# Will this change to a Trainium2 kernel pass its check?

The kernel runs 3 model parts in a row (fnetl, yuan, dsdec) on the 8 cores of one Trainium2 chip. It is written with Tile and Bass and kept as a source tree under src/, which a build step joins into one file. The check builds it, runs it in the instruction-level simulator with the race detector on, and compares the outputs with a reference. The source before the change passes.

## The change

~~~diff
--- a/src/common/arena.py
+++ b/src/common/arena.py
@@ -18,13 +18,13 @@
     def __init__(self, stages):
         self.stages = {s: i for i, s in enumerate(stages)}
         self.buffers, self.parts = {}, {}
-    def add(self, name, shape, first, last, dtype=BF16, parts=1):
+    def add(self, name, shape, first, last, dtype=BF16, parts=1, axis=1):
         assert name not in self.parts, name
         self.parts[name] = parts
         shape = list(shape)
         if parts > 1:
-            assert shape[1] % parts == 0
-            shape[1] //= parts
+            assert shape[axis] % parts == 0
+            shape[axis] //= parts
         for i in range(parts):
             one = f"{name}.{i}" if parts > 1 else name
             born = first[i] if isinstance(first, tuple) else first
@@ -56,6 +56,10 @@
             return self[name][:, k]
         per = self.plan.buffers[f"{name}.0"].shape[1]
         return self[f"{name}.{k // per}"][:, k % per]
+    def block(self, name, k, b, m):
+        width = self.plan.buffers[f"{name}.0"].shape[2]
+        lo = 256 * b % width + m
+        return self[f"{name}.{256 * b // width}"][:, k, lo : lo + 255 : 2]
     def bank(self, shape, dtype=F32, name="bank"):
         n = 1
         for s in shape[1:]:
--- a/src/common/places.py
+++ b/src/common/places.py
@@ -1,31 +1,33 @@
 PLACES = {
-    "d_rope": 0, "d_pdiag": 0, "d_mix": 0, "d_h4": 0, "d_part": 0, "y_rot": 256, "d_gc": 256, "vec_raw": 512,
-    "y_cos": 512, "d_x4": 768, "d_rope_vec": 1152, "y_wg.3": 1280, "d_hid": 2304, "y_tail": 2304, "d_y": 2304,
-    "y_rows": 6400, "d_yT": 6400, "f_all0": 6784, "y_hsend": 6784, "y_sta": 6784, "d_sq": 6784, "y_mixa": 7040,
-    "y_sqa": 7296, "d_wuv": 7552, "y_rsend": 9600, "y_wd.3": 9600, "f_cen": 10880, "f_w_up.1": 11904, "y_q": 13696,
-    "y_hid": 13696, "f_y": 14976, "f_sin_d.2": 16000, "f_hid": 16000, "y_res": 17536, "d_h": 17536, "d_wg.2": 17536,
-    "d_qn": 18304, "d_krraw": 18304, "d_krrow": 18368, "d_qr": 18432, "d_wuk": 18816, "y_pa": 18816, "y_stb": 19584,
-    "f_x.3": 20096, "y_pta": 20864, "d_wukT": 20864, "y_sin": 21120, "y_sin_rows": 22144, "d_rope_rows": 22400,
-    "y_mask": 22656, "y_cos_rest": 22912, "y_cos_rows": 23040, "y_xa": 23040, "y_wg.2": 23296, "ident": 28800,
-    "y_wu.1": 29056, "ones": 34560, "f_all1": 34816, "y_n": 34816, "y_mallb": 34816, "d_wo.1": 34816,
-    "y_partb": 34816, "f_part0": 36864, "d_wo.0": 38912, "f_x.4": 39936, "y_twice": 39936, "f_sin_t": 41984,
-    "d_lat.0": 43008, "f_cos_d.1": 43264, "d_wd.1": 44288, "f_mixed": 47360, "y_recvb": 48384, "f_cos_t": 49920,
-    "f_w_up.0": 51200, "y_xallb": 51200, "f_w_down.0": 55296, "d_pall": 57856, "y_wg.0": 59392, "f_cos_d.2": 64896,
-    "y_wd.0": 64896, "y_hall": 68992, "d_wq.1": 68992, "d_wg.0": 68992, "f_xT1": 74112, "d_newT": 74496,
-    "d_opart": 74496, "d_krT": 74560, "y_sin_rest": 74752, "d_turn": 74880, "d_qsend": 75136, "d_ctx": 75264,
-    "vec": 75712, "f_x.0": 75904, "y_stallb": 75904, "y_xb": 76928, "onesf": 77952, "f_w_down.1": 78464, "d_x": 78464,
-    "y_wd.2": 79232, "f_xT0": 82560, "power": 83328, "y_wk.0": 83392, "y_wd.4": 83392, "f_g_b": 87488,
-    "y_wd.1": 87488, "f_res": 89536, "vec_rows": 90944, "d_ctxall": 91584, "y_wu.2": 91968, "f_sin_d.3": 97472,
-    "f_part1": 97472, "parts_in": 97472, "f_x.1": 101568, "d_ql": 103616, "y_stalla": 104384, "y_wg.1": 104640,
-    "d_which": 110144, "y_wu.3": 110208, "y_wu.0": 115712, "f_cos_d.3": 121216, "d_lat.2": 121216, "d_wd.3": 121216,
-    "f_cos_d.0": 125312, "d_wd.0": 125312, "d_pnew": 129408, "f_x.2": 129600, "y_xalla": 129600, "y_wv.1": 131648,
-    "y_ptb": 131648, "y_h2a": 131648, "y_sqb": 131648, "d_rotT": 131648, "d_wu.1": 131648, "y_mixb": 133696,
-    "f_own": 135744, "y_v": 135744, "vec_blocks": 137792, "y_wq.1": 137984, "y_wd.5": 137984, "y_wo.1": 142080,
-    "d_latT.2": 142080, "d_wu.2": 142080, "y_wq.0": 146176, "d_pT": 147584, "d_wd.2": 147584, "d_qrp": 150272,
-    "d_new": 150464, "f_sin_d.1": 151488, "d_lat.1": 151488, "d_wd.5": 151680, "f_n": 155584, "f_sin_d.0": 157632,
-    "d_rotn": 159680, "d_wg.1": 159680, "f_recv1": 162752, "y_h": 162752, "d_wkv": 162752, "d_latT.1": 165184,
-    "d_wu.0": 165184, "y_wo.0": 168000, "d_wu.3": 170688, "f_recv0": 172096, "y_k": 172096, "d_latT.0": 173376,
-    "d_wd.4": 176192, "y_wk.1": 177344, "y_resin": 181440, "d_wq.0": 181568, "d_wg.3": 181568, "y_wv.0": 182720,
-    "f_turned": 186816, "d_qrecv": 187712, "y_malla": 188288, "d_p": 188288, "f_b_b": 188416,
+    "f_cos_d.0": 0, "d_lat.0": 0, "d_mix": 0, "d_pall": 0, "f_cos_d.1": 4096, "d_wd.0": 6144, "y_tail": 6144,
+    "d_y": 6144, "f_cos_d.2": 8192, "d_lat.1": 8192, "y_rows": 10240, "d_yT": 10240, "f_cos_d.3": 12288,
+    "d_wd.1": 12288, "f_sin_d.0": 16384, "d_lat.2": 16384, "d_wd.2": 18432, "f_sin_d.1": 20480, "f_recv0": 24576,
+    "y_xallb": 24576, "y_partb0": 24576, "y_partb1": 29312, "f_g_b": 29824, "f_xT0": 31872, "y_cos_rows": 32512,
+    "y_wg.0": 32768, "y_recvb0": 34048, "y_wg.1": 38272, "y_recvb1": 38784, "d_x4": 43520, "y_wg.2": 43776,
+    "d_h4": 45056, "d_part": 45056, "d_hid": 45824, "y_wg.3": 49280, "y_wu.0": 54784, "y_wu.1": 60288,
+    "y_wu.2": 65792, "y_wu.3": 71296, "f_recv1": 76800, "y_wd.0": 76800, "f_w_down.0": 82048, "f_cen": 82048,
+    "y_wd.1": 82944, "f_b_b": 86144, "f_xT1": 88192, "y_sin_rows": 88832, "y_hall": 89088, "y_wd.2": 89088,
+    "y_wq.0": 94208, "y_wd.3": 95232, "f_w_down.1": 98304, "y_n": 98304, "y_hsend": 100352, "parts_in": 101376,
+    "f_w_up.0": 102400, "f_part0": 102400, "vec_rows": 106496, "d_turn": 107008, "d_rope_rows": 107264,
+    "y_wq.1": 107520, "y_ptb": 107520, "d_latT.0": 107520, "d_pT": 107520, "d_wd.3": 107520, "d_pdiag": 109056,
+    "y_pta": 109568, "y_sqa": 109568, "y_wk.0": 111616, "d_wu.0": 113664, "f_w_up.1": 115712, "f_part1": 115712,
+    "y_mallb": 115712, "d_latT.1": 115712, "d_wu.1": 119168, "f_sin_d.2": 119808, "y_twice": 119808, "y_wo.0": 123904,
+    "d_latT.2": 123904, "d_wu.2": 124672, "y_wo.1": 128000, "d_opart": 130176, "d_ctx": 130944, "y_wk.1": 132096,
+    "d_wq.0": 132096, "d_wg.0": 132096, "y_wv.0": 136192, "d_wg.1": 137600, "d_wq.1": 138240, "y_wv.1": 140288,
+    "d_krrow": 143104, "d_newT": 143232, "d_krT": 143296, "d_krraw": 143360, "f_all0": 144384, "f_y": 144384,
+    "y_hid": 144384, "y_v": 146432, "d_rotn": 148224, "d_wg.2": 148224, "f_all1": 149504, "y_h": 151296,
+    "d_wkv": 151296, "d_wukT": 153728, "d_wg.3": 153728, "f_sin_d.3": 154624, "f_hid": 154624, "y_mixa": 155776,
+    "d_h": 155776, "y_sta": 156032, "y_malla": 156416, "d_qn": 156544, "d_qr": 156672, "d_wuk": 158464,
+    "y_pa": 158464, "f_cos_t": 158720, "y_sqb": 159232, "d_rotT": 159232, "d_wu.3": 159232, "y_cos_rest": 160000,
+    "y_sin_rest": 160128, "vec_raw": 160256, "d_rope_vec": 160384, "f_res": 160512, "y_res": 160512, "y_mixb": 161792,
+    "y_resin": 161920, "y_h2a": 162816, "f_x.0": 163200, "y_q": 163200, "y_cos": 164480, "f_x.1": 165248,
+    "d_wuv": 165376, "f_x.2": 167296, "y_xalla": 167424, "d_new": 169472, "f_x.3": 170496, "y_k": 170496,
+    "d_wo.0": 170496, "y_rsend": 171776, "f_x.4": 172544, "d_wo.1": 172544, "y_sin": 173056, "f_own": 174592,
+    "d_wo.2": 174592, "f_mixed": 176640, "d_wo.3": 176640, "y_stallb": 178688, "f_sin_t": 179200, "y_xb": 179712,
+    "y_mask": 180480, "d_ql": 180736, "onesf": 181504, "y_rot": 182016, "d_gc": 182016, "d_qsend": 183040,
+    "f_n": 183616, "d_x": 183616, "y_stb": 184384, "d_p": 184384, "f_turned": 185664, "d_sq": 186496,
+    "d_qrecv": 187264, "ident": 187840, "ones": 188096, "d_ctxall": 188352, "vec": 188736, "vec_blocks": 188928,
+    "d_rope": 189120, "y_xa": 189376, "y_stalla": 189632, "d_pnew": 189888, "d_qrp": 190080, "power": 190272,
+    "d_which": 190336,
 }
 
--- a/src/common/stream.py
+++ b/src/common/stream.py
@@ -1,14 +1,15 @@
 from src.common.base import P
 RING = 10
 class Load:
-    def __init__(self, name, src, dst, clear):
-        self.name, self.src, self.dst, self.clear = name, src, dst, clear
+    def __init__(self, name, pieces, clear):
+        self.name, self.pieces, self.clear = name, pieces, clear
 class Stream:
     def __init__(self, tc, arena):
         self.tc, self.nc, self.arena, self.queue, self.issued = tc, tc.nc, arena, [], 0
         self.ring = [tc.alloc_semaphore(f"stream_{i}") for i in range(RING)]
-    def add(self, name, src, dst=None, clear=None):
-        self.queue.append(Load(name, src, dst, clear))
+    def add(self, name, *pieces, clear=None):
+        pieces = [q if isinstance(q, tuple) else (q, lambda t: t[:]) for q in pieces]
+        self.queue.append(Load(name, pieces, clear))
     def mark(self, name):
         self.queue.append(name)
     def advance(self, stage):
@@ -26,18 +27,24 @@
         self.issued += 1
         if load.clear:
             self.nc.gpsimd.memset(load.clear(tile), 0.0)
-        with self.tc.tile_critical(name=f"load_{self.issued}", done={(sem, 16): [tile]}):
-            self.nc.sync.dma_start(out=load.dst(tile) if load.dst else tile[:], in_=load.src).then_inc(sem, 16)
+        with self.tc.tile_critical(name=f"load_{self.issued}", done={(sem, 16 * len(load.pieces)): [tile]}):
+            for src, dst in load.pieces:
+                self.nc.sync.dma_start(out=dst(tile), in_=src).then_inc(sem, 16)
 def by_block(s, ins, name, key, step):
     w = ins[key].rearrange("(b p m) n -> p b m n", p=P, m=2)
     for i in range(8 // step):
-        view = lambda t: t[:].rearrange("p (b m) n -> p b m n", m=2)
-        s.add(name if step == 8 else f"{name}.{i}", w[:, i * step : (i + 1) * step], view)
-def by_rows(s, ins, name, key, tiles):
+        pieces = [(w[:, i * step : (i + 1) * step, m, :], lambda t, m=m: t[:, m::2, :]) for m in range(2)]
+        s.add(name if step == 8 else f"{name}.{i}", *pieces)
+def by_columns(s, ins, name, key, tiles, parts):
     w = ins[key]
-    rows = w.shape[0]
-    for i in range(tiles):
-        n = min(P, rows - P * i)
-        clear = (lambda t, n=n: t[: P - n, :, :]) if n < P else None
-        s.add(f"{name}.{i}", w[P * i : P * i + n, :], lambda t, n=n: t[P - n :, 0, :], clear)
+    rows, width = w.shape[0], 2048 // parts
+    full = rows // P
+    for i in range(parts):
+        cols = slice(width * i, width * (i + 1))
+        pieces = [(w[: P * full, cols].rearrange("(k p) n -> p k n", p=P), lambda t: t[:, :full, :])]
+        clear, n = None, rows - P * full
+        if n:
+            pieces.append((w[P * full :, cols], lambda t, n=n: t[P - n :, full, :]))
+            clear = lambda t, n=n: t[: P - n, full, :]
+        s.add(f"{name}.{i}", *pieces, clear=clear)
 
--- a/src/dsdec/output.py
+++ b/src/dsdec/output.py
@@ -4,7 +4,6 @@
 from src.common.rows import to_rows
 from src.dsdec.config import B, CT, HEADS, HID, KT, T
 from src.dsdec.normed import rms_columns
-COLS = [slice(256 * (o // 2) + o % 2, 256 * (o // 2 + 1), 2) for o in range(KT)]
 def mix(tc, a):
     nc = tc.nc
     bank = a.bank((P, HEADS, T))
@@ -15,7 +14,7 @@
     nc.vector.tensor_copy(a["d_mix"][:], bank[:])
     part = a.bank((P, KT, T))
     for o in range(KT):
-        chain(nc, part[:, o, :], ((a.at("d_wo", h)[:, COLS[o]], a["d_mix"][:, h, :]) for h in range(HEADS)))
+        chain(nc, part[:, o, :], ((a.block("d_wo", h, o // 2, o % 2), a["d_mix"][:, h, :]) for h in range(HEADS)))
     nc.vector.tensor_copy(a["d_opart"][:], part[:])
 def gate_up(tc, a, pool, first, second):
     nc = tc.nc
@@ -34,7 +33,7 @@
     nc = tc.nc
     part = a.bank((P, KT, T))
     for o in range(KT):
-        chain(nc, part[:, o, :], ((a.at("d_wd", j)[:, COLS[o]], a["d_hid"][:, j, :]) for j in range(6)))
+        chain(nc, part[:, o, :], ((a.block("d_wd", j, o // 2, o % 2), a["d_hid"][:, j, :]) for j in range(6)))
     nc.vector.tensor_copy(a["d_part"][:], part[:])
 def final(tc, a, out):
     nc = tc.nc
--- a/src/dsdec/plan.py
+++ b/src/dsdec/plan.py
@@ -1,5 +1,5 @@
 from src.common.base import F32, MESH, P
-from src.common.stream import by_block, by_rows
+from src.common.stream import by_block, by_columns
 from src.dsdec.config import B, C, CT, D, HEADS, HIDC, KT, KVC, ROT, ROWS, S, SEND, ST, T
 SPEC = {
     "dsdec_w_q": (None, MESH),
@@ -24,10 +24,10 @@
     p.add("d_wq", (P, KT, HEADS * 192), "y_attn", "d_q", parts=2)
     p.add("d_wkv", (P, KT * KVC + P - KVC), "y_attn", "d_q")
     p.add("d_gc", (B, C), "y_attn", "d_kv")
-    p.add("d_wo", (P, HEADS, D), "d_in", "d_mix", parts=2)
+    p.add("d_wo", (P, HEADS, D), "d_in", "d_mix", parts=4, axis=2)
     p.add("d_wg", (P, KT, HIDC), ("d_kv", "d_kv", "d_attn", "d_attn"), "d_gu", parts=4)
     p.add("d_wu", (P, KT, HIDC), "d_ctx", "d_gu", parts=4)
-    p.add("d_wd", (P, 6, D), "d_mix", "d_down", parts=6)
+    p.add("d_wd", (P, 6, D), "d_mix", "d_down", parts=4, axis=2)
     p.add("d_rope", (P, P), "start", "d_kv")
     p.add("d_turn", (P, P), "start", "f_up")
     p.add("d_rope_rows", (2, 4, 32), "start", "f_up")
@@ -64,17 +64,17 @@
     p.add("d_y", (T, D), "d_out", "d_out")
 def cache_loads(s, ins):
     for b in range(B):
-        s.add(f"d_lat.{b}", ins["dsdec_lat_past"][b].rearrange("(p t) c -> p t c", p=P), lambda x: x[:, 0])
-    s.add("d_rotn", ins["dsdec_rot_past"].rearrange("b (p t) c -> p b t c", p=P))
+        s.add(f"d_lat.{b}", (ins["dsdec_lat_past"][b].rearrange("(t p) c -> p t c", p=P), lambda x: x[:, 0]))
+    s.add("d_rotn", *[(ins["dsdec_rot_past"][b].rearrange("(t p) c -> p t c", p=P), lambda x, b=b: x[:, b]) for b in range(B)])
     s.add("d_wuk", ins["dsdec_w_uk"].rearrange("(p k) h e -> p k h e", p=P))
     s.add("d_wuv", ins["dsdec_w_uv"].rearrange("(p k) h e -> p k h e", p=P))
 def weights(s, ins):
     by_block(s, ins, "d_wq", "dsdec_w_q", 4)
     w = ins["dsdec_w_kv"].rearrange("(b p m) n -> p b (m n)", p=P, m=2)
-    s.add("d_wkv", w, lambda t: t[:, : KT * KVC].rearrange("p (b x) -> p b x", b=8), lambda t: t[:, KT * KVC :])
+    s.add("d_wkv", (w, lambda t: t[:, : KT * KVC].rearrange("p (b x) -> p b x", b=8)), clear=lambda t: t[:, KT * KVC :])
     s.add("d_gc", ins["dsdec_g_c"].rearrange("(o d) -> o d", o=1).to_broadcast([B, C]))
-    by_rows(s, ins, "d_wo", "dsdec_w_o", 2)
+    by_columns(s, ins, "d_wo", "dsdec_w_o", 2, 4)
     by_block(s, ins, "d_wg", "dsdec_w_gate", 2)
     by_block(s, ins, "d_wu", "dsdec_w_up", 2)
-    by_rows(s, ins, "d_wd", "dsdec_w_down", 6)
+    by_columns(s, ins, "d_wd", "dsdec_w_down", 6, 4)
 
--- a/src/schedule.py
+++ b/src/schedule.py
@@ -14,7 +14,6 @@
 from src.fnetl.config import CHUNKS
 from src.yuan import attend, enter, finish as yfinish, mlp as ymlp, oproj, qkv, tables
 from src.yuan import plan as yplan
-from src.yuan.mlp import SLOTS
 STAGES = ("start", "f_dft", "f_up", "f_down", "f_out", "y_qkv", "y_attn", "y_o", "y_gu", "y_down",
           "d_in", "d_q", "d_kv", "d_attn", "d_ctx", "d_mix", "d_gu", "d_down", "b_rows", "d_out", "end")
 GATHER, TO_EACH = "repeat", "rearrange"
@@ -81,16 +80,23 @@
         ex.wait(3)
         ex.wait(4)
         ymlp.scale_input(tc, a, pool, "b")
-    mlp = [project, scale] + [lambda j=j: ymlp.gate_up_b(tc, a, pool, j) for j in range(6)]
-    return Filler(mlp + [lambda r=r, m=m: ymlp.down_b(tc, a, r, m) for r, m in SLOTS])
+    mlp, banks = [project, scale], {}
+    for j in range(6):
+        mlp += [lambda j=j: ymlp.gate_b(tc, a, banks, j), lambda j=j: ymlp.up_b(tc, a, pool, banks, j)]
+    return Filler(mlp + [lambda r=r, m=m: ymlp.down_b(tc, a, r, m) for m in range(2) for r in range(8)])
+def bulk_send(a, ex, m):
+    ex.send(m, a[f"y_recvb{m}"][:], a[f"y_partb{m}"][:], TO_EACH, "R p S t -> S p R t")
 def bulk_rows(tc, a, ex, y1, outs):
-    part = a["y_partb"][:].rearrange("p s m t -> p s (m t)")
-    ex.send(0, a["y_recvb"][:].rearrange("p r m t -> p r (m t)"), part, TO_EACH, "R p S x -> S p R x")
+    nc = tc.nc
+    bulk_send(a, ex, 1)
     yfinish.tail(tc, a, outs[1])
-    ex.wait(0)
-    yfinish.rows(tc, a)
-    ex.send(1, y1.rearrange("r p t c -> r p (t c)"), a["y_rows"][:].rearrange("p t c -> p (t c)"), GATHER, "R p x -> S R p x")
-    ex.wait(1)
+    banks = yfinish.own(nc, a)
+    for m in range(2):
+        ex.wait(m)
+        yfinish.add(nc, a, banks, m)
+    yfinish.rows(nc, a, banks)
+    ex.send(2, y1.rearrange("r p t c -> r p (t c)"), a["y_rows"][:].rearrange("p t c -> p (t c)"), GATHER, "R p x -> S R p x")
+    ex.wait(2)
     yfinish.store(tc, y1, outs[1])
 def last_tokens(tc, a, s, ex, pool, cached, mlp):
     nc = tc.nc
@@ -128,8 +134,8 @@
     query.run(tc, a, lambda: cached.take(2))
     ex.send(7, a["d_qrecv"][:], a["d_qsend"][:], TO_EACH, "R p S x -> S p R x")
     cached.rest()
+    mlp.take(1)
     s.advance("d_q")
-    mlp.take(2)
     ex.wait(7)
     dattend.gather_queries(nc, a)
     newkey.rows(tc, a, pool)
@@ -140,7 +146,7 @@
     dattend.scores(nc, a, banks, 1024)
     s.advance("d_kv")
     normalized(nc, pool, banks, ROWS, SCALE)
-    mlp.take(1)
+    mlp.take(2)
     s.advance("d_attn")
     dattend.context(nc, a)
     flat = a["d_ctx"][:].rearrange("p s k h -> p s (k h)")
@@ -150,19 +156,21 @@
     ex.wait(8)
     output.mix(tc, a)
     ex.send(9, a["parts_in"][:], a["d_opart"][:], GATHER, "R p k t -> S p R k t")
-    mlp.take(2)
+    mlp.take(4)
     s.advance("d_mix")
     ex.wait(9)
 def ends(tc, a, s, ex, pool, mlp, y1, outs):
-    output.gate_up(tc, a, pool, lambda: mlp.take(6), lambda: mlp.take(2))
+    output.gate_up(tc, a, pool, lambda: mlp.take(4), lambda: mlp.take(2))
     s.advance("d_gu")
     output.down(tc, a)
-    ex.send(2, a["d_pall"][:], a["d_part"][:], GATHER, "R p k t -> S p R k t")
+    ex.send(3, a["d_pall"][:], a["d_part"][:], GATHER, "R p k t -> S p R k t")
+    mlp.take(len(mlp.pieces) - 8)
+    bulk_send(a, ex, 0)
     mlp.rest()
     s.advance("d_down")
     bulk_rows(tc, a, ex, y1, outs)
     s.advance("b_rows")
-    ex.wait(2)
+    ex.wait(3)
     output.final(tc, a, outs[2])
 def load_order(s, ins):
     fplan.loads(s, ins)
@@ -170,10 +178,10 @@
     s.mark("x1")
     fplan.late_loads(s, ins)
     yplan.attention_weights(s, ins)
+    s.mark("parts")
     yplan.gate_weights(s, ins)
-    s.mark("parts")
+    s.mark("y0")
     yplan.up_weights(s, ins)
-    s.mark("y0")
     yplan.down_weights(s, ins)
     dplan.cache_loads(s, ins)
     dplan.weights(s, ins)
@@ -204,6 +212,6 @@
             last_tokens(tc, a, s, ex, pool, cached, mlp)
             nc.sync.dma_start(out=outs[0][:, :], in_=y0[:, :])
             dsdec(tc, a, s, ex, pool, cached, mlp)
-        with exchange(tc, [a["y_recvb"][:], y1.rearrange("r p t c -> r p (t c)"), a["d_pall"][:]], 3) as ex, tc.manual_schedule(engines=ENGINES):
+        with exchange(tc, [a["y_recvb0"][:], a["y_recvb1"][:], y1.rearrange("r p t c -> r p (t c)"), a["d_pall"][:]], 4) as ex, tc.manual_schedule(engines=ENGINES):
             ends(tc, a, s, ex, pool, mlp, y1, outs)
 
--- a/src/yuan/finish.py
+++ b/src/yuan/finish.py
@@ -3,15 +3,18 @@
 from src.common.rows import to_rows
 from src.yuan.config import BULK, NEXT
 PIECES = ((0, P), (P, P), (2 * P, BULK - 2 * P))
-def rows(tc, a):
-    nc = tc.nc
+def own(nc, a):
+    banks = [a.bank((P, 2, P)) for _ in PIECES]
+    for t, ((lo, n), bank) in enumerate(zip(PIECES, banks)):
+        x = a["y_xb"][:, :, lo : lo + n] if t < 2 else a["y_xa"][:, :, :n]
+        weave(nc, [(bank[:n, m, :], x[:, m, :], a["ident"][:], m == 0) for m in range(2)])
+    return banks
+def add(nc, a, banks, m):
+    for (lo, n), bank in zip(PIECES, banks):
+        weave(nc, [(bank[:n, m, :], a[f"y_recvb{m}"][:, r, lo : lo + n], a["ident"][:], False) for r in range(8)])
+def rows(nc, a, banks):
     nc.gpsimd.memset(a["y_rows"][:, 2, :], 0.0)
-    for t, (lo, n) in enumerate(PIECES):
-        bank = a.bank((P, 2, P))
-        x = a["y_xb"][:, :, lo : lo + n] if t < 2 else a["y_xa"][:, :, :n]
-        steps = [(bank[:n, m, :], x[:, m, :], a["ident"][:], m == 0) for m in range(2)]
-        steps += [(bank[:n, m, :], a["y_recvb"][:, r, m, lo : lo + n], a["ident"][:], False) for m in range(2) for r in range(8)]
-        weave(nc, steps)
+    for t, ((_, n), bank) in enumerate(zip(PIECES, banks)):
         out = a["y_rows"][:n, t, :].rearrange("t (p m) -> t m p", m=2)
         (nc.vector.tensor_copy if t % 2 else nc.scalar.copy)(out, bank[:n, :, :])
 def store(tc, gathered, out):
--- a/src/yuan/mlp.py
+++ b/src/yuan/mlp.py
@@ -28,24 +28,25 @@
         for bank, w in zip(banks, ("y_wg", "y_wu")):
             products(nc, a, w, bank[:, j, :], "a", j)
     silu_times(nc, pool, a["y_hid"][:, :, 256:], banks[0][:], banks[1][:], "y_a")
-def gate_up_b(tc, a, pool, j):
+def gate_b(tc, a, banks, j):
+    banks[j] = [a.bank((P, 256)) for _ in range(2)]
+    products(tc.nc, a, "y_wg", banks[j][0][:], "b", j)
+def up_b(tc, a, pool, banks, j):
     nc = tc.nc
-    banks = [a.bank((P, 256)) for _ in range(2)]
-    for bank, w in zip(banks, ("y_wg", "y_wu")):
-        products(nc, a, w, bank[:], "b", j)
-    silu_times(nc, pool, a["y_hid"][:, j, :256], banks[0][:], banks[1][:], "y_b")
+    products(nc, a, "y_wu", banks[j][1][:], "b", j)
+    silu_times(nc, pool, a["y_hid"][:, j, :256], banks[j][0][:], banks[j][1][:], "y_b")
 def down_a(tc, a):
     nc = tc.nc
     bank = a.bank((P, KT, T - BULK))
     for b in range(8):
         for m in range(2):
-            pairs = [(a.at("y_wd", j)[:, 256 * b + m : 256 * (b + 1) : 2], a["y_hid"][:, j, BULK:]) for j in range(6)]
+            pairs = [(a.block("y_wd", j, b, m), a["y_hid"][:, j, BULK:]) for j in range(6)]
             chain(nc, bank[:, 2 * b + m, :], pairs)
     nc.vector.tensor_copy(a["y_pa"][:], bank[:])
 def down_b(tc, a, r, m):
     nc = tc.nc
     b = block_of(r)
     bank = a.bank((P, BULK))
-    chain(nc, bank[:], ((a.at("y_wd", j)[:, 256 * b + m : 256 * (b + 1) : 2], a["y_hid"][:, j, :BULK]) for j in range(6)))
-    (nc.vector.tensor_copy if m else nc.scalar.copy)(a["y_partb"][:, r, m, :], bank[:])
+    chain(nc, bank[:], ((a.block("y_wd", j, b, m), a["y_hid"][:, j, :BULK]) for j in range(6)))
+    (nc.vector.tensor_copy if r % 2 else nc.scalar.copy)(a[f"y_partb{m}"][:, r, :], bank[:])
 
--- a/src/yuan/plan.py
+++ b/src/yuan/plan.py
@@ -1,5 +1,5 @@
 from src.common.base import BLOCK_AXES, F32, MESH, P
-from src.common.stream import by_block, by_rows
+from src.common.stream import by_block, by_columns
 from src.yuan.config import BULK, D, HEADS, HIDC, KT, NEXT, T, TOK
 SPEC = {
     "yuan_w_q": (None, MESH),
@@ -16,7 +16,7 @@
     p.add("y_wo", (P, KT, 256), "start", "y_down", parts=2)
     p.add("y_wg", (P, KT, HIDC), "start", "d_mix", parts=4)
     p.add("y_wu", (P, KT, HIDC), "start", "d_mix", parts=4)
-    p.add("y_wd", (P, 6, D), ("y_qkv",) * 3 + ("y_attn",) * 3, "d_down", parts=6)
+    p.add("y_wd", (P, 6, D), ("y_qkv",) * 2 + ("y_attn",) * 2, "d_down", parts=4, axis=2)
     for n in ("y_cos", "y_sin"):
         p.add(f"{n}_rows", (P, 2, 64), "start", "f_up")
         p.add(f"{n}_rest", (64, 64), "start", "f_up")
@@ -51,10 +51,11 @@
     p.add("y_stalla", (8, 64), "y_qkv", "d_mix", F32)
     p.add("y_stallb", (8, 256), "y_qkv", "d_mix", F32)
     p.add("parts_in", (P, 8, KT, NEXT), "y_qkv", "d_gu")
-    p.add("y_recvb", (P, 8, 2, BULK), "d_gu", "b_rows")
     p.add("y_hid", (P, 6, T), "y_gu", "d_down")
     p.add("y_pa", (P, KT, NEXT), "y_down", "d_q")
-    p.add("y_partb", (P, 8, 2, BULK), "d_gu", "d_out")
+    for m in range(2):
+        p.add(f"y_recvb{m}", (P, 8, BULK), "d_gu", "b_rows")
+        p.add(f"y_partb{m}", (P, 8, BULK), "d_gu", "d_out")
     p.add("y_rows", (P, 3, 256), "b_rows", "b_rows")
     p.add("y_tail", (NEXT, D), "b_rows", "b_rows")
 def loads(s, ins):
@@ -74,5 +75,5 @@
 def up_weights(s, ins):
     by_block(s, ins, "y_wu", "yuan_w_up", 2)
 def down_weights(s, ins):
-    by_rows(s, ins, "y_wd", "yuan_w_down", 6)
+    by_columns(s, ins, "y_wd", "yuan_w_down", 6, 4)
 
~~~

## Review

The diff moves stage use in src/schedule.py: filler pieces are split, bulk_send is issued twice, and exchange slots are renumbered to four. Which order do the filler pieces, sends and stage advances take around these hunks?

~~~text
$ cat -n src/schedule.py | sed -n '60,139p'
60	        for k in range(8):
61	            qkv.fold(tc, a, "y_wq", k)
62	        ffinish.run(tc, a, pool, gated_waits(s, ex, CHUNKS, "parts", fmlp.received(a, CHUNKS - 1), "f_down"))
63	        enter.scaled(tc, a, pool)
64	        ex.send(4, a["y_hall"][:], a["y_hsend"][:], GATHER, "R p k t -> S p R k t")
65	        enter.residual(tc, a)
66	        ex.send(5, a["y_resin"][:].rearrange("p r m t -> p r (m t)"), a["y_rsend"][:].rearrange("p s d m t -> p (s d) (m t)"), TO_EACH, "R p S x -> S p R x")
67	        for w in "kv":
68	            for k in range(8):
69	                qkv.fold(tc, a, f"y_w{w}", k)
70	        ex.send(6, y0[:, :], a["f_y"][:], GATHER, "R p d -> S (R p) d")
71	        for i in (4, 5, 6):
72	            ex.wait(i)
73	    s.gate("y0", a["y_hall"][:], "f_out")
74	def mlp_pieces(tc, a, ex, pool):
75	    def project():
76	        ex.wait(2)
77	        oproj.run(tc, a, "b")
78	        ex.send(3, a["y_xallb"][:], a["y_xb"][:], GATHER, "R p m t -> S p R m t")
79	        ex.send(4, a["y_stallb"][:], a["y_stb"][:], GATHER, "R p t -> S (R p) t")
80	    def scale():
81	        ex.wait(3)
82	        ex.wait(4)
83	        ymlp.scale_input(tc, a, pool, "b")
84	    mlp = [project, scale] + [lambda j=j: ymlp.gate_up_b(tc, a, pool, j) for j in range(6)]
85	    return Filler(mlp + [lambda r=r, m=m: ymlp.down_b(tc, a, r, m) for r, m in SLOTS])
86	def bulk_rows(tc, a, ex, y1, outs):
87	    part = a["y_partb"][:].rearrange("p s m t -> p s (m t)")
88	    ex.send(0, a["y_recvb"][:].rearrange("p r m t -> p r (m t)"), part, TO_EACH, "R p S x -> S p R x")
89	    yfinish.tail(tc, a, outs[1])
90	    ex.wait(0)
91	    yfinish.rows(tc, a)
92	    ex.send(1, y1.rearrange("r p t c -> r p (t c)"), a["y_rows"][:].rearrange("p t c -> p (t c)"), GATHER, "R p x -> S R p x")
93	    ex.wait(1)
94	    yfinish.store(tc, y1, outs[1])
95	def last_tokens(tc, a, s, ex, pool, cached, mlp):
96	    nc = tc.nc
97	    bulk = attend.Bulk(nc, a, pool)
98	    attention = Filler(bulk.pieces())
99	    bank = attend.last_scores(nc, a)
100	    bulk.scores(0)
101	    attend.last_mix(nc, a, attend.last_weights(nc, a, pool, bank))
102	    ex.send(0, a["y_malla"][:], a["y_mixa"][:], GATHER, "R p m t -> S p R m t")
103	    attention.take(3)
104	    s.advance("y_attn")
105	    ex.wait(0)
106	    oproj.run(tc, a, "a")
107	    ex.send(1, a["y_xalla"][:], a["y_xa"][:], GATHER, "R p m t -> S p R m t")
108	    ex.send(5, a["y_stalla"][:], a["y_sta"][:], GATHER, "R p t -> S (R p) t")
109	    attention.rest()
110	    ex.send(2, a["y_mallb"][:], a["y_mixb"][:], GATHER, "R p m t -> S p R m t")
111	    s.advance("y_o")
112	    ex.wait(1)
113	    ex.wait(5)
114	    ymlp.scale_input(tc, a, pool, "a")
115	    ymlp.gate_up_a(tc, a, pool)
116	    cached.take(2)
117	    s.advance("y_gu")
118	    ymlp.down_a(tc, a)
119	    ex.send(6, a["parts_in"][:], a["y_pa"][:], GATHER, "R p k t -> S p R k t")
120	    mlp.take(1)
121	    cached.take(3)
122	    s.advance("y_down")
123	    ex.wait(6)
124	def dsdec(tc, a, s, ex, pool, cached, mlp):
125	    nc = tc.nc
126	    query.enter(tc, a, pool, lambda: cached.take(4))
127	    s.advance("d_in")
128	    query.run(tc, a, lambda: cached.take(2))
129	    ex.send(7, a["d_qrecv"][:], a["d_qsend"][:], TO_EACH, "R p S x -> S p R x")
130	    cached.rest()
131	    s.advance("d_q")
132	    mlp.take(2)
133	    ex.wait(7)
134	    dattend.gather_queries(nc, a)
135	    newkey.rows(tc, a, pool)
136	    banks = []
137	    for lo in (0, 512):
138	        dattend.scores(nc, a, banks, lo)
139	    newkey.columns(tc, a)
~~~

Lines 126-139 show mlp pieces between advances, and lines 86-94 the old single send; the end of the filler stands beyond line 139. The diff's load_order, advance and ends hunks lie there. Which loads precede the marks, which stage does each advance name, and what surrounds the exchanges?

~~~text
$ cat -n src/schedule.py | sed -n '140,212p'
140	    dattend.scores(nc, a, banks, 1024)
141	    s.advance("d_kv")
142	    normalized(nc, pool, banks, ROWS, SCALE)
143	    mlp.take(1)
144	    s.advance("d_attn")
145	    dattend.context(nc, a)
146	    flat = a["d_ctx"][:].rearrange("p s k h -> p s (k h)")
147	    ex.send(8, a["d_ctxall"][:].rearrange("p r k h -> p r (k h)"), flat, TO_EACH, "R p S x -> S p R x")
148	    s.advance("d_ctx")
149	    mlp.take(2)
150	    ex.wait(8)
151	    output.mix(tc, a)
152	    ex.send(9, a["parts_in"][:], a["d_opart"][:], GATHER, "R p k t -> S p R k t")
153	    mlp.take(2)
154	    s.advance("d_mix")
155	    ex.wait(9)
156	def ends(tc, a, s, ex, pool, mlp, y1, outs):
157	    output.gate_up(tc, a, pool, lambda: mlp.take(6), lambda: mlp.take(2))
158	    s.advance("d_gu")
159	    output.down(tc, a)
160	    ex.send(2, a["d_pall"][:], a["d_part"][:], GATHER, "R p k t -> S p R k t")
161	    mlp.rest()
162	    s.advance("d_down")
163	    bulk_rows(tc, a, ex, y1, outs)
164	    s.advance("b_rows")
165	    ex.wait(2)
166	    output.final(tc, a, outs[2])
167	def load_order(s, ins):
168	    fplan.loads(s, ins)
169	    yplan.loads(s, ins)
170	    s.mark("x1")
171	    fplan.late_loads(s, ins)
172	    yplan.attention_weights(s, ins)
173	    yplan.gate_weights(s, ins)
174	    s.mark("parts")
175	    yplan.up_weights(s, ins)
176	    s.mark("y0")
177	    yplan.down_weights(s, ins)
178	    dplan.cache_loads(s, ins)
179	    dplan.weights(s, ins)
180	def program(tc, ins, outs):
181	    nc = tc.nc
182	    with tc.tile_pool(name="arena", bufs=1) as sbuf, tc.tile_pool(name="banks", bufs=8, space=bass.MemoryType.PSUM) as psum, tc.tile_pool(name="small", bufs=2) as small, tc.tile_pool(name="work", bufs=1) as work:
183	        pool = Scratch(small, work)
184	        a = Arena(tc, make_plan(), sbuf, psum)
185	        s = Stream(tc, a)
186	        load_order(s, ins)
187	        y0 = nc.dram_tensor("y0_all", [640, 1024], BF16)
188	        y1 = nc.dram_tensor("y1_all", [8, 128, 3, 256], BF16)[:, :, :, :]
189	        with tc.manual_schedule(engines=ENGINES):
190	            consts.build(tc, a)
191	            me = nc.gpsimd.partition_id()
192	            nc.gpsimd.dma_start(out=a["f_own"][:], in_=ins["fnetl_x"][bass.ds(me * 80, 80), :])
193	            consts.load(tc, a, ins)
194	            dtables.load(nc, nc.gpsimd, a, ins)
195	            ffinish.pads(nc, a)
196	            s.advance(None)
197	            s.advance("start")
198	            fnetl(tc, a, s, pool, ins, y0)
199	        windows = [a[n][:] for n in ("y_malla", "y_xalla", "y_mallb", "y_xallb", "y_stallb", "y_stalla", "parts_in", "d_qrecv", "d_ctxall")]
200	        with exchange(tc, windows, 10) as ex, tc.manual_schedule(engines=ENGINES):
201	            qkv.run(tc, a, pool)
202	            s.advance("y_qkv")
203	            cached, mlp = Filler(cache.pieces(tc, a)), mlp_pieces(tc, a, ex, pool)
204	            last_tokens(tc, a, s, ex, pool, cached, mlp)
205	            nc.sync.dma_start(out=outs[0][:, :], in_=y0[:, :])
206	            dsdec(tc, a, s, ex, pool, cached, mlp)
207	        with exchange(tc, [a["y_recvb"][:], y1.rearrange("r p t c -> r p (t c)"), a["d_pall"][:]], 3) as ex, tc.manual_schedule(engines=ENGINES):
208	            ends(tc, a, s, ex, pool, mlp, y1, outs)
~~~

The lines of src/schedule.py read so far call s.advance, s.mark and s.gate, and the diff changes Load, Stream.add and Stream.issue in src/common/stream.py. Which stage lets a load be issued?

~~~text
$ cat -n src/common/stream.py | sed -n '1,43p'
1	from src.common.base import P
2	RING = 10
3	class Load:
4	    def __init__(self, name, src, dst, clear):
5	        self.name, self.src, self.dst, self.clear = name, src, dst, clear
6	class Stream:
7	    def __init__(self, tc, arena):
8	        self.tc, self.nc, self.arena, self.queue, self.issued = tc, tc.nc, arena, [], 0
9	        self.ring = [tc.alloc_semaphore(f"stream_{i}") for i in range(RING)]
10	    def add(self, name, src, dst=None, clear=None):
11	        self.queue.append(Load(name, src, dst, clear))
12	    def mark(self, name):
13	        self.queue.append(name)
14	    def advance(self, stage):
15	        self.now = -1 if stage is None else self.arena.plan.stages[stage]
16	        while self.queue and not isinstance(self.queue[0], str) and self.arena.plan.free_after(self.queue[0].name) <= self.now:
17	            self.issue(self.queue.pop(0))
18	    def gate(self, name, ap, stage):
19	        assert self.queue[0] == name, self.queue[0]
20	        self.queue.pop(0)
21	        self.nc.sync.keepalive_nop([self.nc.sync.lower_ap(ap)])
22	        self.advance(stage)
23	    def issue(self, load):
24	        tile = self.arena[load.name]
25	        sem = self.ring[self.issued % RING]
26	        self.issued += 1
27	        if load.clear:
28	            self.nc.gpsimd.memset(load.clear(tile), 0.0)
29	        with self.tc.tile_critical(name=f"load_{self.issued}", done={(sem, 16): [tile]}):
30	            self.nc.sync.dma_start(out=load.dst(tile) if load.dst else tile[:], in_=load.src).then_inc(sem, 16)
31	def by_block(s, ins, name, key, step):
32	    w = ins[key].rearrange("(b p m) n -> p b m n", p=P, m=2)
33	    for i in range(8 // step):
34	        view = lambda t: t[:].rearrange("p (b m) n -> p b m n", m=2)
35	        s.add(name if step == 8 else f"{name}.{i}", w[:, i * step : (i + 1) * step], view)
36	def by_rows(s, ins, name, key, tiles):
37	    w = ins[key]
38	    rows = w.shape[0]
39	    for i in range(tiles):
40	        n = min(P, rows - P * i)
41	        clear = (lambda t, n=n: t[: P - n, :, :]) if n < P else None
42	        s.add(f"{name}.{i}", w[P * i : P * i + n, :], lambda t, n=n: t[P - n :, 0, :], clear)
~~~

Stream.advance issues the load at the head of the queue, before any mark, once plan.free_after is reached (lines 14-17). Takes before ends sum to 1+2+1+2+2=8 in src/schedule.py, but 1+1+2+2+4=10 after the split, leaving gates and ups 4 and 5 inside ends. How does Arena place and reuse overlapping tiles?

~~~text
$ cat -n src/common/arena.py | sed -n '1,75p'
1	from src.common.base import BF16, F32, P
2	from src.common.places import PLACES
3	SBUF_BYTES = 188 * 1024
4	BANK_BYTES = 2048
5	BANKS = 8
6	def size_of(dtype):
7	    return 4 if dtype == F32 else 2
8	class Buffer:
9	    def __init__(self, name, shape, dtype, first, last):
10	        self.name, self.shape, self.dtype, self.first, self.last, self.at = name, list(shape), dtype, first, last, None
11	        n = size_of(dtype)
12	        for s in self.shape[1:]:
13	            n *= s
14	        self.bytes = (n + 63) // 64 * 64
15	    def meets(self, other):
16	        return self.first <= other.last and other.first <= self.last
17	class Plan:
18	    def __init__(self, stages):
19	        self.stages = {s: i for i, s in enumerate(stages)}
20	        self.buffers, self.parts = {}, {}
21	    def add(self, name, shape, first, last, dtype=BF16, parts=1):
22	        assert name not in self.parts, name
23	        self.parts[name] = parts
24	        shape = list(shape)
25	        if parts > 1:
26	            assert shape[1] % parts == 0
27	            shape[1] //= parts
28	        for i in range(parts):
29	            one = f"{name}.{i}" if parts > 1 else name
30	            born = first[i] if isinstance(first, tuple) else first
31	            self.buffers[one] = Buffer(one, shape, dtype, self.stages[born], self.stages[last])
32	    def place(self):
33	        buffers = list(self.buffers.values())
34	        assert PLACES.keys() == self.buffers.keys(), sorted(PLACES.keys() ^ self.buffers.keys())
35	        for b in buffers:
36	            b.at = PLACES[b.name]
37	            assert b.at + b.bytes <= SBUF_BYTES, f"{b.name} ends at {b.at + b.bytes}"
38	        for i, b in enumerate(buffers):
39	            for o in buffers[:i]:
40	                assert not (b.meets(o) and b.at < o.at + o.bytes and o.at < b.at + b.bytes), f"{b.name} and {o.name} collide"
41	    def free_after(self, name):
42	        b = self.buffers[name]
43	        older = [o.last for o in self.buffers.values() if o is not b and o.at < b.at + b.bytes and b.at < o.at + o.bytes and o.last < b.first]
44	        return max(older, default=-1)
45	class Arena:
46	    def __init__(self, tc, plan, sbuf, psum):
47	        self.tc, self.plan, self.sbuf, self.psum, self.tiles = tc, plan, sbuf, psum, {}
48	    def __getitem__(self, name):
49	        if name not in self.tiles:
50	            b = self.plan.buffers[name]
51	            self.tiles[name] = self.sbuf.tile(b.shape, b.dtype, name=name, offset=b.at)
52	        return self.tiles[name]
53	    def at(self, name, k):
54	        parts = self.plan.parts[name]
55	        if parts == 1:
56	            return self[name][:, k]
57	        per = self.plan.buffers[f"{name}.0"].shape[1]
58	        return self[f"{name}.{k // per}"][:, k % per]
59	    def bank(self, shape, dtype=F32, name="bank"):
60	        n = 1
61	        for s in shape[1:]:
62	            n *= s
63	        assert n * size_of(dtype) <= BANK_BYTES and shape[0] <= P
64	        return self.psum.tile(list(shape), dtype, name=name, tag="bank")
65	class Scratch:
66	    def __init__(self, small, work):
67	        self.small, self.work = small, work
68	    def tile(self, shape, dtype, name):
69	        n = size_of(dtype)
70	        for s in shape[1:]:
71	            n *= s
72	        return (self.work if n > 1024 else self.small).tile(shape, dtype, name=name)
~~~

The diff places y_recvb0 at 34048 and y_wg.0 at 32768, so plan life decides whether they may share bytes. Up to which stage does src/yuan/plan.py keep y_wg, y_wu, y_xallb, y_hid and the other tiles of this filler?

~~~text
$ cat -n src/yuan/plan.py | sed -n '11,78p'
11	    "yuan_w_down": (MESH, None),
12	}
13	def buffers(p):
14	    for w in "qkv":
15	        p.add(f"y_w{w}", (P, KT, HEADS * P), "start", "y_qkv", parts=2)
16	    p.add("y_wo", (P, KT, 256), "start", "y_down", parts=2)
17	    p.add("y_wg", (P, KT, HIDC), "start", "d_mix", parts=4)
18	    p.add("y_wu", (P, KT, HIDC), "start", "d_mix", parts=4)
19	    p.add("y_wd", (P, 6, D), ("y_qkv",) * 3 + ("y_attn",) * 3, "d_down", parts=6)
20	    for n in ("y_cos", "y_sin"):
21	        p.add(f"{n}_rows", (P, 2, 64), "start", "f_up")
22	        p.add(f"{n}_rest", (64, 64), "start", "f_up")
23	        p.add(n, (P, T), "f_up", "y_qkv")
24	    p.add("y_twice", (P, 3, 2, 64), "f_up", "f_up")
25	    p.add("y_rot", (P, P), "start", "y_qkv")
26	    p.add("y_mask", (P, P), "start", "y_o")
27	    p.add("y_n", (80, 1024), "f_out", "f_out")
28	    p.add("y_hsend", (P, 8, TOK), "f_out", "y_qkv")
29	    p.add("y_rsend", (P, 4, 2, 2, TOK), "f_out", "y_qkv")
30	    p.add("y_hall", (P, 8, 8, TOK), "f_dft", "y_qkv")
31	    p.add("y_resin", (P, 8, 2, TOK), "f_dft", "y_qkv")
32	    p.add("y_res", (P, 2, T), "y_qkv", "y_down")
33	    p.add("y_h", (P, 8, T), "y_qkv", "y_qkv")
34	    p.add("y_q", (P, HEADS, T), "y_qkv", "y_o")
35	    p.add("y_k", (P, HEADS, T), "y_qkv", "y_o")
36	    p.add("y_v", (P, 3, HEADS * P), "y_qkv", "y_o")
37	    p.add("y_pta", (P, 3, P), "y_attn", "y_attn")
38	    p.add("y_ptb", (P, HEADS, 2, 256), "y_attn", "y_o")
39	    p.add("y_mixa", (P, HEADS, 64), "y_attn", "y_gu")
40	    p.add("y_mixb", (P, HEADS, 256), "y_attn", "y_down")
41	    for g, n in (("a", 64), ("b", 256)):
42	        stage = {"a": "y_o", "b": "y_down"}[g]
43	        p.add(f"y_x{g}", (P, 2, n), stage, "b_rows")
44	        p.add(f"y_sq{g}", (P, 2, n), stage, stage)
45	        p.add(f"y_st{g}", (1, n), stage, {"a": "y_down", "b": "d_kv"}[g], F32)
46	    p.add("y_h2a", (P, 8, 2, 64), "y_gu", "y_gu")
47	    p.add("y_malla", (P, 8, HEADS, 64), "y_qkv", "y_down")
48	    p.add("y_mallb", (P, 8, HEADS, 256), "y_qkv", "y_down")
49	    p.add("y_xalla", (P, 8, 2, 64), "y_qkv", "d_mix")
50	    p.add("y_xallb", (P, 8, 2, 256), "y_qkv", "d_mix")
51	    p.add("y_stalla", (8, 64), "y_qkv", "d_mix", F32)
52	    p.add("y_stallb", (8, 256), "y_qkv", "d_mix", F32)
53	    p.add("parts_in", (P, 8, KT, NEXT), "y_qkv", "d_gu")
54	    p.add("y_recvb", (P, 8, 2, BULK), "d_gu", "b_rows")
55	    p.add("y_hid", (P, 6, T), "y_gu", "d_down")
56	    p.add("y_pa", (P, KT, NEXT), "y_down", "d_q")
57	    p.add("y_partb", (P, 8, 2, BULK), "d_gu", "d_out")
58	    p.add("y_rows", (P, 3, 256), "b_rows", "b_rows")
59	    p.add("y_tail", (NEXT, D), "b_rows", "b_rows")
60	def loads(s, ins):
61	    for name, key in (("y_cos", "yuan_cos"), ("y_sin", "yuan_sin")):
62	        s.add(f"{name}_rows", ins[key][:256, :].rearrange("(t p) e -> p t e", p=P))
63	        s.add(f"{name}_rest", ins[key][256:, :])
64	def attention_weights(s, ins):
65	    for w in "qkv":
66	        src = ins[f"yuan_w_{w}"].rearrange("(h p k) n -> p h k n", h=2, p=P)
67	        for h in range(2):
68	            s.add(f"y_w{w}.{h}", src[:, h])
69	    src = ins["yuan_w_o"].rearrange("(k p) n -> p k n", p=P)
70	    for h in range(2):
71	        s.add(f"y_wo.{h}", src[:, 8 * h : 8 * h + 8])
72	def gate_weights(s, ins):
73	    by_block(s, ins, "y_wg", "yuan_w_gate", 2)
74	def up_weights(s, ins):
75	    by_block(s, ins, "y_wu", "yuan_w_up", 2)
76	def down_weights(s, ins):
77	    by_rows(s, ins, "y_wd", "yuan_w_down", 6)
~~~

Plan ends y_wg, y_wu and y_xallb at d_mix (lines 17, 18, 50) and keeps y_hid to d_down; the place check at lines 38-40 trusts those stages. free_after gates loads. Where are exchange, Filler, weave and the readers of y_xallb defined?

~~~text
$ grep -rnE 'def exchange|class Exchange|class Filler|def weave|def chain|def products|def take|def rest|mlp\.take|y_xallb|y_stallb|"d_x4"|"d_h4"|"d_hid"|"d_part"|SLOTS|def (block_of|gather_queries|normalized)' src
src/schedule.py:17:from src.yuan.mlp import SLOTS
src/schedule.py:78:        ex.send(3, a["y_xallb"][:], a["y_xb"][:], GATHER, "R p m t -> S p R m t")
src/schedule.py:79:        ex.send(4, a["y_stallb"][:], a["y_stb"][:], GATHER, "R p t -> S (R p) t")
src/schedule.py:85:    return Filler(mlp + [lambda r=r, m=m: ymlp.down_b(tc, a, r, m) for r, m in SLOTS])
src/schedule.py:120:    mlp.take(1)
src/schedule.py:132:    mlp.take(2)
src/schedule.py:143:    mlp.take(1)
src/schedule.py:149:    mlp.take(2)
src/schedule.py:153:    mlp.take(2)
src/schedule.py:157:    output.gate_up(tc, a, pool, lambda: mlp.take(6), lambda: mlp.take(2))
src/schedule.py:160:    ex.send(2, a["d_pall"][:], a["d_part"][:], GATHER, "R p k t -> S p R k t")
src/schedule.py:199:        windows = [a[n][:] for n in ("y_malla", "y_xalla", "y_mallb", "y_xallb", "y_stallb", "y_stalla", "parts_in", "d_qrecv", "d_ctxall")]
src/common/base.py:12:def block_of(core):
src/common/places.py:2:    "d_rope": 0, "d_pdiag": 0, "d_mix": 0, "d_h4": 0, "d_part": 0, "y_rot": 256, "d_gc": 256, "vec_raw": 512,
src/common/places.py:3:    "y_cos": 512, "d_x4": 768, "d_rope_vec": 1152, "y_wg.3": 1280, "d_hid": 2304, "y_tail": 2304, "d_y": 2304,
src/common/places.py:13:    "f_w_up.0": 51200, "y_xallb": 51200, "f_w_down.0": 55296, "d_pall": 57856, "y_wg.0": 59392, "f_cos_d.2": 64896,
src/common/places.py:16:    "vec": 75712, "f_x.0": 75904, "y_stallb": 75904, "y_xb": 76928, "onesf": 77952, "f_w_down.1": 78464, "d_x": 78464,
src/common/exchange.py:3:class Exchange:
src/common/exchange.py:12:def exchange(tc, outs, sends):
src/common/pe.py:1:def chain(nc, out, pairs, first=True, last=True):
src/common/pe.py:5:def weave(nc, steps):
src/common/softmax.py:2:def normalized(nc, pool, parts, rows, scale):
src/common/ordering.py:1:class Filler:
src/common/ordering.py:6:    def take(self, n):
src/common/ordering.py:9:    def rest(self):
src/dsdec/output.py:25:    nc.vector.tensor_copy(a["d_x4"][:], bank[:])
src/dsdec/output.py:26:    rms_columns(nc, a, pool, a["d_x4"][:], a["d_h4"][:], "dsdec_g_m", first)
src/dsdec/output.py:30:            chain(nc, bank[:, j, :], ((a.at(w, k)[:, HID[j] : HID[j] + P], a["d_h4"][:, k, :]) for k in range(KT)))
src/dsdec/output.py:31:    silu_times(nc, pool, a["d_hid"][:], banks[0][:], banks[1][:], "d_a")
src/dsdec/output.py:37:        chain(nc, part[:, o, :], ((a.at("d_wd", j)[:, COLS[o]], a["d_hid"][:, j, :]) for j in range(6)))
src/dsdec/output.py:38:    nc.vector.tensor_copy(a["d_part"][:], part[:])
src/dsdec/output.py:43:    nc.vector.tensor_tensor(a["d_yT"][:], bank[:], a["d_x4"][:], ALU.add)
src/dsdec/plan.py:58:    p.add("d_x4", (P, KT, T), "d_gu", "d_out", F32)
src/dsdec/plan.py:59:    p.add("d_h4", (P, KT, T), "d_gu", "d_gu")
src/dsdec/plan.py:60:    p.add("d_hid", (P, 6, T), "d_gu", "d_down")
src/dsdec/plan.py:61:    p.add("d_part", (P, KT, T), "d_down", "d_out")
src/dsdec/attend.py:5:def gather_queries(nc, a):
src/yuan/mlp.py:7:H2 = {"a": "y_h2a", "b": "y_xallb"}
src/yuan/mlp.py:8:SLOTS = [(r, m) for r in range(8) for m in range(2)]
src/yuan/mlp.py:19:    for r, m in SLOTS:
(45 lines in all)
~~~

The grep puts Exchange at src/common/exchange.py:3 and exchange at line 12, H2 maps b to y_xallb (mlp.py:7), and Filler stands in src/common/ordering.py. Does opening the exchange claim the y_recvb tiles before the filler's last gates read y_wg?

~~~text
$ cat -n src/common/exchange.py | sed -n '1,40p'
1	from contextlib import contextmanager
2	from src.common.base import ALL
3	class Exchange:
4	    def __init__(self, cc):
5	        self.cc, self.incs = cc, {}
6	    def send(self, i, out, src, kind, pattern):
7	        self.incs[i] = (self.cc.remote_dma_broadcast_einops(out, src, remote_sem=self.cc.sems[i], **{kind: pattern}), out)
8	    def wait(self, i):
9	        inc, out = self.incs[i]
10	        self.cc.wait_inc(self.cc.sems[i], inc, acquire=[out])
11	@contextmanager
12	def exchange(tc, outs, sends):
13	    with tc.collective(replica_groups=ALL, shared_outs=outs, sems=sends) as cc:
14	        yield Exchange(cc)
15	def share(tc, sends):
16	    with exchange(tc, [s[0] for s in sends], len(sends)) as ex:
17	        for i, one in enumerate(sends):
18	            ex.send(i, *one)
19	        for i in range(len(sends)):
20	            ex.wait(i)
~~~

The earlier grep places the Filler class at src/common/ordering.py:1, with take at line 6 and rest at line 9; the counts of mlp pieces depend on it. Does take(n) run exactly n pieces, so that 10 of the 14 head pieces precede ends?

~~~text
$ cat -n src/common/ordering.py | sed -n '1,14p'
1	class Filler:
2	    def __init__(self, pieces=()):
3	        self.pieces = list(pieces)
4	    def add(self, *pieces):
5	        self.pieces += pieces
6	    def take(self, n):
7	        for _ in range(min(n, len(self.pieces))):
8	            self.pieces.pop(0)()
9	    def rest(self):
10	        self.take(len(self.pieces))
~~~

Arena.__getitem__ (arena.py:48-52) makes each tile by sbuf.tile with an offset on first use, and the exchange windows are made in an argument of schedule.py:207. Which lines of lib/ decide what a tile at an offset does with older tiles over the same bytes?

~~~text
$ grep -rnE 'offset|released|already released|overlap' lib/concourse/tile.py
(library or docs, not printed)
~~~

Filler.take runs n pieces while that many remain, so gates and ups 4 and 5 run inside ends; exchange passes windows as shared_outs to tc.collective. Where do the libraries handle collective entry, shared_outs and tile allocation at an offset?

~~~text
$ grep -rnE 'def collective|shared_outs|offset: |offset=|[Dd]eadlock|def (wait_inc|tile|_alloc|allocate|release|keepalive_nop|tile_critical)\b|after (it was )?released|evict|[Uu]se.after' lib/concourse/tile.py
(library or docs, not printed)
~~~

The grep pointed into tile.py at line 93, on slot state and deadlock, at 1581 for tile and 2266-2528 for collective; it did not show how an offset tile treats an older one. What do the docs say of overlapping offsets and of release?

~~~text
$ grep -rnE 'offset=|overlapp|[Rr]eleased?\b|[Dd]eadlock|[Ss]tale|shared_outs' docs
(library or docs, not printed)
~~~

Docs 02-tile.md, line 48, on tiles placed with offset=: the first write into such a tile is held until the last use of those written before it on the same bytes. Line 206, on tc.manual_schedule: the build fails with a deadlock where an instruction needs a pool slot and only an instruction written later on its own engine frees it. d_x4 (43520) shares bytes with y_wg.1 (38272 plus 5504 is 43776). What does rms_columns, called at output.py:26 after d_x4, run first on the tensor engine?

~~~text
$ cat -n src/dsdec/normed.py | sed -n '1,40p'
1	from src.common.base import ACT, ALU, F32, P
2	from src.common.consts import EPS, columns
3	from src.common.norms import rsqrt, spread
4	from src.common.pe import chain
5	from src.dsdec.config import D, KT, T
6	def rms_columns(nc, a, pool, x, out, gain, meanwhile):
7	    nc.scalar.activation(a["d_sq"][:], x, ACT.Square)
8	    total = a.bank((T, 1))
9	    chain(nc, total[:], ((a["d_sq"][:, k, :], a["ones"][:, 0:1]) for k in range(KT)))
10	    scaled = pool.tile([P, KT, T], F32, name="d_scaled")
11	    g = columns(a, gain).unsqueeze(2).to_broadcast([P, KT, T])
12	    nc.vector.tensor_tensor(scaled[:], x, g, ALU.mult)
13	    r = pool.tile([T, 1], F32, name="d_rms")
14	    rsqrt(nc, a, r[:], total[:], 1.0 / D, EPS)
15	    meanwhile()
16	    everywhere = spread(nc, a, pool, r, T)
17	    nc.vector.tensor_tensor(out, scaled[:], everywhere[:].unsqueeze(1).to_broadcast([P, KT, T]), ALU.mult)
~~~

normed.py:6-17 answers it: the ones chain at line 9 on d_sq, squared from d_x4 at line 7, is written before meanwhile() at line 15. Gates 4 and 5 run there and still read y_wg, whose bytes d_x4 takes. The products body and the collective entry were not read. Does the build find this cycle?

## Verdict

1. The change splits six gate/up pieces into twelve and moves PLACES. Before ends, old takes sum to 1+2+1+2+2=8 (schedule.py:120, 132, 143, 149, 153): project, scale and six pairs. New takes are 1+1+2+2+4=10 of 14, so gates and ups 4 and 5 run in ends.
2. Plan still ends y_wg, y_wu and y_xallb at d_mix (yuan/plan.py:17, 18, 50). arena.py:38-40 compares declared stages, so it sees no collision.
3. y_wg.1 is at 38272, ending at 43776; d_x4 starts at 43520, born d_gu (dsdec/plan.py:58). y_recvb0 (34048), claimed at exchange entry, also overlaps y_wg.0.
4. Weighing most: output.py:25 writes d_x4, and that write waits for y_wg.1's users. The chain at normed.py:9 needs d_sq, made from d_x4 at line 7. Gates 4 and 5 follow only at meanwhile(), line 15. The chain waits for d_x4, d_x4 for gate 5, and gate 5 stands behind the chain: a cycle. That products reads y_wg.1 is likely; its body was not read.
5. Slots 0 to 3 match their windows, and block selects the same columns as the old slices. Still open: the stream semaphore's count with several DMAs, the permuted cache order, and bank reuse between own and add; each weighs less than the cycle.

Forecast: deadlock.

## The check

~~~text
tile_stack_fnetl_yuan_dsdec.py: 38 modules, 1423 lines
E   concourse.bass_interp.DeadlockException: Deadlock detected!
E   Tile y_recvb0_2570 (needed by I-2573, InstRemoteDMABroadcastHostgenTriggerAnt from src/common/exchange.py:13) is waiting for a slot of tag 'offset=34048 bytes=4736 bufs=1 align_bytes=32' of pool 'arena' (bufs=1); live tiles on the bytes of that tag's free slots: y_wg.0_776, y_wg.1_782.
E   Tile y_recvb1_2571 (needed by I-2573, InstRemoteDMABroadcastHostgenTriggerAnt from src/common/exchange.py:13) is waiting for a slot of tag 'offset=38784 bytes=4736 bufs=1 align_bytes=32' of pool 'arena' (bufs=1); live tiles on the bytes of that tag's free slots: y_wg.1_782.
E   Tile d_x4_2587 (needed by I-2588, InstTensorCopy from src/dsdec/output.py:24) is waiting for a slot of tag 'offset=43520 bytes=1536 bufs=1 align_bytes=32' of pool 'arena' (bufs=1); live tiles on the bytes of that tag's free slots: y_wg.1_782, y_wg.2_788.
E   If tiles on the same bytes must be live at the same time, give one of them other bytes, for example with offset= or a larger ring window.
Core 0 deadlocked waiting for tile slot y_recvb0_2570 (space=SB, bytes=606208, tag=Some("offset=34048 bytes=4736 bufs=1 align_bytes=32_arena_95")) in I-2573
Core 0 deadlocked waiting for tile slot y_recvb1_2571 (space=SB, bytes=606208, tag=Some("offset=38784 bytes=4736 bufs=1 align_bytes=32_arena_95")) in I-2573
Core 0 deadlocked waiting for tile slot d_x4_2587 (space=SB, bytes=196608, tag=Some("offset=43520 bytes=1536 bufs=1 align_bytes=32_arena_95")) in I-2588
(cores stuck: [0]; every core's waits and its program are in check.log)
1 failed
~~~

## Finding the cause

The build named y_recvb0, y_recvb1 and d_x4 waiting on live y_wg.0, y_wg.1 and y_wg.2, so the forecast deadlock came out, and the exchange entry waits on y_wg as well. The verdict left the products body unread. Which weight parts does one gate or up piece read, and which banks does it hold between pieces?

~~~text
$ cat -n src/yuan/mlp.py | sed -n '1,52p'
1	from src.common.base import ALU, F32, P, block_of
2	from src.common.consts import EPS, column
3	from src.common.gates import silu_times
4	from src.common.norms import rsqrt, spread
5	from src.common.pe import chain
6	from src.yuan.config import BULK, D, GROUPS, HID, KT, T
7	H2 = {"a": "y_h2a", "b": "y_xallb"}
8	SLOTS = [(r, m) for r in range(8) for m in range(2)]
9	def scale_input(tc, a, pool, g):
10	    nc = tc.nc
11	    n = GROUPS[g][1]
12	    rows, cols = min(n, P), (n + P - 1) // P
13	    total = a.bank((rows, cols))
14	    for i in range(cols):
15	        chain(nc, total[:, i : i + 1], [(a[f"y_stall{g}"][:, P * i : P * i + rows], a["onesf"][:8, 0:1])])
16	    compact = pool.tile([rows, cols], F32, name=f"y_rms{g}")
17	    rsqrt(nc, a, compact[:], total[:], 1.0 / D, EPS)
18	    everywhere = spread(nc, a, pool, compact, n)
19	    for r, m in SLOTS:
20	        gain = column(a, "yuan_g_m", 2 * block_of(r) + m)
21	        nc.vector.scalar_tensor_tensor(a[H2[g]][:, r, m, :], a[f"y_xall{g}"][:, r, m, :], gain, everywhere[:], ALU.mult, ALU.mult)
22	def products(nc, a, w, out, g, j):
23	    chain(nc, out, ((a.at(w, 2 * block_of(r) + m)[:, HID[j] : HID[j] + P], a[H2[g]][:, r, m, :]) for r, m in SLOTS))
24	def gate_up_a(tc, a, pool):
25	    nc = tc.nc
26	    banks = [a.bank((P, 6, 64)) for _ in range(2)]
27	    for j in range(6):
28	        for bank, w in zip(banks, ("y_wg", "y_wu")):
29	            products(nc, a, w, bank[:, j, :], "a", j)
30	    silu_times(nc, pool, a["y_hid"][:, :, 256:], banks[0][:], banks[1][:], "y_a")
31	def gate_b(tc, a, banks, j):
32	    banks[j] = [a.bank((P, 256)) for _ in range(2)]
33	    products(tc.nc, a, "y_wg", banks[j][0][:], "b", j)
34	def up_b(tc, a, pool, banks, j):
35	    nc = tc.nc
36	    products(nc, a, "y_wu", banks[j][1][:], "b", j)
37	    silu_times(nc, pool, a["y_hid"][:, j, :256], banks[j][0][:], banks[j][1][:], "y_b")
38	def down_a(tc, a):
39	    nc = tc.nc
40	    bank = a.bank((P, KT, T - BULK))
41	    for b in range(8):
42	        for m in range(2):
43	            pairs = [(a.block("y_wd", j, b, m), a["y_hid"][:, j, BULK:]) for j in range(6)]
44	            chain(nc, bank[:, 2 * b + m, :], pairs)
45	    nc.vector.tensor_copy(a["y_pa"][:], bank[:])
46	def down_b(tc, a, r, m):
47	    nc = tc.nc
48	    b = block_of(r)
49	    bank = a.bank((P, BULK))
50	    chain(nc, bank[:], ((a.block("y_wd", j, b, m), a["y_hid"][:, j, :BULK]) for j in range(6)))
51	    (nc.vector.tensor_copy if r % 2 else nc.scalar.copy)(a[f"y_partb{m}"][:, r, :], bank[:])
~~~

The message lists three waiting tiles in the printed part of the output; the whole log may hold more. What do the wait entries of check.log name, and which instruction stands blocked on the tensor engine?

~~~text
$ grep -rnE 'waiting for|live tiles|gate_b|up_b|normed|mlp\.py|schedule\.py' check.log
2:Core 0, ins I-2590, InstActivation from src/dsdec/normed.py:7 deadlocked waiting for instruction I-2588, InstTensorCopy from src/dsdec/output.py:24 to complete in instruction I-2590
3:Core 0, ins I-2592, InstMatmult from src/common/pe.py:4 deadlocked waiting for instruction I-2590, InstActivation from src/dsdec/normed.py:7 to complete in instruction I-2592
4:Core 0, ins I-2593, InstMatmult from src/common/pe.py:4 deadlocked waiting for instruction I-2590, InstActivation from src/dsdec/normed.py:7 to complete in instruction I-2593
5:Core 0, ins I-2593, InstMatmult from src/common/pe.py:4 deadlocked waiting for instruction I-2592, InstMatmult from src/common/pe.py:4 to start in instruction I-2593
6:Core 0, ins I-2594, InstMatmult from src/common/pe.py:4 deadlocked waiting for instruction I-2590, InstActivation from src/dsdec/normed.py:7 to complete in instruction I-2594
7:Core 0, ins I-2594, InstMatmult from src/common/pe.py:4 deadlocked waiting for instruction I-2593, InstMatmult from src/common/pe.py:4 to start in instruction I-2594
8:Core 0, ins I-2595, InstMatmult from src/common/pe.py:4 deadlocked waiting for instruction I-2590, InstActivation from src/dsdec/normed.py:7 to complete in instruction I-2595
9:Core 0, ins I-2595, InstMatmult from src/common/pe.py:4 deadlocked waiting for instruction I-2594, InstMatmult from src/common/pe.py:4 to start in instruction I-2595
10:Core 0, ins I-2596, InstMatmult from src/common/pe.py:4 deadlocked waiting for instruction I-2590, InstActivation from src/dsdec/normed.py:7 to complete in instruction I-2596
11:Core 0, ins I-2596, InstMatmult from src/common/pe.py:4 deadlocked waiting for instruction I-2595, InstMatmult from src/common/pe.py:4 to start in instruction I-2596
12:Core 0, ins I-2597, InstMatmult from src/common/pe.py:4 deadlocked waiting for instruction I-2590, InstActivation from src/dsdec/normed.py:7 to complete in instruction I-2597
13:Core 0, ins I-2597, InstMatmult from src/common/pe.py:4 deadlocked waiting for instruction I-2596, InstMatmult from src/common/pe.py:4 to start in instruction I-2597
14:Core 0, ins I-2598, InstMatmult from src/common/pe.py:4 deadlocked waiting for instruction I-2590, InstActivation from src/dsdec/normed.py:7 to complete in instruction I-2598
15:Core 0, ins I-2598, InstMatmult from src/common/pe.py:4 deadlocked waiting for instruction I-2597, InstMatmult from src/common/pe.py:4 to start in instruction I-2598
16:Core 0, ins I-2599, InstMatmult from src/common/pe.py:4 deadlocked waiting for instruction I-2590, InstActivation from src/dsdec/normed.py:7 to complete in instruction I-2599
17:Core 0, ins I-2599, InstMatmult from src/common/pe.py:4 deadlocked waiting for instruction I-2598, InstMatmult from src/common/pe.py:4 to start in instruction I-2599
18:Core 0, ins I-2600, InstMatmult from src/common/pe.py:4 deadlocked waiting for instruction I-2590, InstActivation from src/dsdec/normed.py:7 to complete in instruction I-2600
[cut]
~~~

The tiles that wait are needed at the entry of the exchange that program opens around ends, and in ends itself, so the counts taken before it in the changed tree matter. Which take calls stand in src/schedule.py after the change, and with what counts?

~~~text
$ grep -rnE 'mlp\.take|mlp\.rest|mlp\.pieces|bulk_send|s\.advance|ex\.wait|output\.' src/schedule.py
30:        ex.wait(first + CHUNKS - 1)
32:    return [lambda c=c: ex.wait(first + c) for c in range(CHUNKS - 1)] + [last]
47:        s.advance("f_dft")
53:        s.advance("f_up")
58:        s.advance("f_down")
71:            ex.wait(i)
75:        ex.wait(2)
80:        ex.wait(3)
81:        ex.wait(4)
87:def bulk_send(a, ex, m):
91:    bulk_send(a, ex, 1)
95:        ex.wait(m)
99:    ex.wait(2)
110:    s.advance("y_attn")
111:    ex.wait(0)
117:    s.advance("y_o")
118:    ex.wait(1)
119:    ex.wait(5)
123:    s.advance("y_gu")
126:    mlp.take(1)
128:    s.advance("y_down")
129:    ex.wait(6)
133:    s.advance("d_in")
137:    mlp.take(1)
138:    s.advance("d_q")
139:    ex.wait(7)
147:    s.advance("d_kv")
149:    mlp.take(2)
150:    s.advance("d_attn")
154:    s.advance("d_ctx")
155:    mlp.take(2)
156:    ex.wait(8)
157:    output.mix(tc, a)
159:    mlp.take(4)
160:    s.advance("d_mix")
161:    ex.wait(9)
163:    output.gate_up(tc, a, pool, lambda: mlp.take(4), lambda: mlp.take(2))
164:    s.advance("d_gu")
165:    output.down(tc, a)
167:    mlp.take(len(mlp.pieces) - 8)
(49 lines in all)
~~~

schedule.py now takes 1, 1, 2, 2 and 4 pieces at lines 126, 137, 149, 155 and 159, and mlp.py:22-23 reads weight parts through SLOTS for each gate or up piece. check.log line 3 shows the chain at pe.py:4 waiting on normed.py:7. Do counts of 4 and 6 at lines 155 and 159 clear every slot wait?

The message names y_recvb0, y_recvb1 and d_x4 waiting for the bytes of live y_wg.0, y_wg.1 and y_wg.2. The change splits each gate_up_b piece into gate_b and up_b, so 14 pieces precede the down pieces, but src/schedule.py:126, 137, 149, 155 and 159 take 1+1+2+2+4=10. The unchanged take(2) at line 155, with the take(4) at line 159, sets it off: gates and ups 4 and 5 are left for ends. The plan ends y_wg at d_mix. The exchange entry claims y_recvb there and output.py:24 writes d_x4, both before those last reads of y_wg. check.log lines 2 and 3 show normed.py:7 waiting for d_x4 and the pe.py:4 chain waiting for normed.py:7; the remaining gates are written behind that chain on the same engine.

~~~diff
--- a/src/schedule.py
+++ b/src/schedule.py
@@ -152,11 +152,11 @@
     flat = a["d_ctx"][:].rearrange("p s k h -> p s (k h)")
     ex.send(8, a["d_ctxall"][:].rearrange("p r k h -> p r (k h)"), flat, TO_EACH, "R p S x -> S p R x")
     s.advance("d_ctx")
-    mlp.take(2)
+    mlp.take(4)
     ex.wait(8)
     output.mix(tc, a)
     ex.send(9, a["parts_in"][:], a["d_opart"][:], GATHER, "R p k t -> S p R k t")
-    mlp.take(4)
+    mlp.take(6)
     s.advance("d_mix")
     ex.wait(9)
 def ends(tc, a, s, ex, pool, mlp, y1, outs):
~~~

The takes before ends become 1+1+2+4+6=14, so the last y_wg read is written before the exchange opens and before d_x4. The build likely orders the kernel, and the check likely passes; the stream semaphores and the new cache order remain unread.

~~~text
tile_stack_fnetl_yuan_dsdec.py: 38 modules, 1423 lines
Relative error of output 0 in the simulator: 3.906e-03
Relative error of output 1 in the simulator: 7.314e-03
Relative error of output 2 in the simulator: 7.977e-03
1 passed
~~~

The fix was run again with one part left out at a time (lines of the changed kernel):
- src/schedule.py:155: needed; without it: E   concourse.bass_interp.DeadlockException: Deadlock detected!
- src/schedule.py:159: needed; without it: E   concourse.bass_interp.DeadlockException: Deadlock detected!

## Why

After the change, the takes before ends in src/schedule.py sum to 10 of 14 head pieces, so gates and ups 4 and 5 are written after the exchange entry and after the chain of normed.py:9. The build stopped with y_recvb0, y_recvb1 and d_x4 waiting on bytes of live y_wg parts: normed.py:7 waits for the d_x4 copy, the pe.py:4 matmuls wait for normed.py:7, and the late gates, which read y_wg, stand behind those matmuls. Whether the y_recvb waits alone would stop the build is not isolated. Taking 4 and 6 at lines 155 and 159 passed; undoing either edit deadlocked. In these runs the kernel passed with every bulk gate and up piece written before ends (8 of 8 head pieces before the change, 14 of 14 after the fix) and deadlocked with 10 or 12 of 14.

Read before the verdict: src/schedule.py:60-139, src/schedule.py:140-212, src/common/stream.py:1-43, src/common/arena.py:1-75, src/yuan/plan.py:11-78, src/common/exchange.py:1-40, src/common/ordering.py:1-14, src/dsdec/normed.py:1-40.
